# Will this change to a Trainium2 kernel pass its check?

The kernel runs 3 model parts in a row (ditl, santa, persimmon) on the 8 cores of one Trainium2 chip. It is written with Tile and Bass and kept as a source tree under src/, which a build step joins into one file. The check builds it, runs it in the instruction-level simulator with the race detector on, and compares the outputs with a reference. The source before the change passes.

## The change

~~~diff
--- a/src/persimmon/layer.py
+++ b/src/persimmon/layer.py
@@ -58,8 +58,15 @@
             values.sums(env, m, s, spread.pop())
     return step
 def collect(env):
-    m, steps = env.persimmon, (values.groups, values.mixes, lambda *args: None)
-    return lambda s, t: steps[t](env, m, s)
+    m = env.persimmon
+    def step(s, t):
+        if t in (0, 0.5, 1):
+            values.part(env, m, s, int(2 * t))
+        if t == 1:
+            values.weighted(env, m, s)
+        if t == 1.5:
+            values.mixes(env, m, s)
+    return step
 def mix(env, cc, slot):
     exchange.gather(cc, slot, env.persimmon.mixes[:], env.persimmon.mix[:], "R p k t -> S p R k t")
 def output(env, slot):
--- a/src/persimmon/values.py
+++ b/src/persimmon/values.py
@@ -2,7 +2,7 @@
 def sums(env, m, s, ready):
     nc, c, a = env.nc, env.consts, env.arena
     nc.tensor.wait_ge(s.dve.sem, ready)
-    ps, turned = a.bank(0), a.bank(2).bitcast(BF16)[0:64, 0:192]
+    ps, turned = a.bank(2), a.bank(3).bitcast(BF16)[0:64, 0:192]
     for h in range(4):
         nc.tensor.transpose(turned[:, 48 * h : 48 * h + 48], m.v[:, h, :], c.ident[0:48, 0:48])
     for i in range(9):
@@ -17,7 +17,7 @@
     by_pair = lambda ap: ap.rearrange("p (b h) -> p b h", h=4)
     s.dve.up(nc.vector.tensor_tensor(out=by_pair(m.vp[:]), in0=by_head(turned), in1=by_pair(m.vp[:]), op=MUL))
     s.free(s.pe, m.v, m.px, c.ident, c.ones)
-    s.free(s.dve, m.rec, m.vp, *a.banks(0, 2))
+    s.free(s.dve, m.rec, m.vp, *a.banks(2))
 def part(env, m, s, j):
     nc, o, v = env.nc, env.arena.bank(1), env.stream.get(f"c_v{j}")
     for g in range(8 * j, 8 * j + 8):
@@ -26,10 +26,8 @@
             last = nc.tensor.matmul(o[:, 16 * g : 16 * g + 16], v[:, g % 8, i * 128 : (i + 1) * 128], rhs, start=i == 0, stop=i == 3)
     s.pe.up(last)
     s.free(s.pe, v, m.px, env.arena.psum[1])
-def groups(env, m, s):
+def weighted(env, m, s):
     nc, o = env.nc, env.arena.bank(1)
-    for j in range(3):
-        part(env, m, s, j)
     nc.vector.wait_ge(s.pe.sem, s.pe.n)
     for rows in (slice(0, 64), slice(64, 128)):
         src = o[rows, 0:384].rearrange("p (g k n) -> p g k n", k=2, n=8)[:, :, rows.start // 64, :]
@@ -39,7 +37,7 @@
     s.free(s.dve, m.rec, m.vp, m.u, *env.arena.banks(0))
     m.mixed = s.dve.n
 def mixes(env, m, s):
-    nc, c, out = env.nc, env.consts, env.arena.bank(3)[:, 0:96]
+    nc, c, out = env.nc, env.consts, env.arena.bank(0)[:, 0:96]
     nc.tensor.wait_ge(s.dve.sem, m.mixed)
     for pair in range(2):
         for h in range(2):
@@ -48,5 +46,5 @@
     nc.scalar.wait_ge(s.pe.sem, s.pe.up(last))
     s.act.up(nc.scalar.copy(m.mix[:].rearrange("p r b -> p (r b)"), out))
     s.free(s.pe, m.u, c.stack)
-    s.free(s.act, m.mix, *env.arena.banks(2))
+    s.free(s.act, m.mix, *env.arena.banks(0))
 
--- a/src/santa/ffn.py
+++ b/src/santa/ffn.py
@@ -60,6 +60,8 @@
             def matmuls(bank):
                 for k in range(cfg.HID):
                     last = nc.tensor.matmul(bank, hids[k // 2][:, k % 2, t * 128 : (t + 1) * 128], ws[k // 2][:, k % 2, nb * 512 : (nb + 1) * 512], start=k == 0, stop=k == cfg.HID - 1)
+                    if between and k == 3:
+                        between(s, t - 0.5)
                 return last
             groups.run(matmuls, (nc.scalar, s.act, lambda bank: [nc.scalar.copy(part[:, t, :], bank)]))
             s.free(s.act, a.psum[groups.banks[t % 2]])
@@ -75,13 +77,11 @@
     fold, ps, cols = env.consts.fold[:].rearrange("p t f -> p (t f)"), a.bank(b), slice(512 * pair, 512 * pair + 512)
     zs, y, x1 = [getattr(m, f"z{nb}") for nb in nbs], (m.ya, m.yb)[pair] if g else getattr(m, f"yo{nbs[0]}"), (m.x10, m.x11)[g]
     rows = slice(0, 128) if len(nbs) == 2 else slice(64 * (nbs[0] // 2), 64 * (nbs[0] // 2) + 64)
-    if len(nbs) == 2:
-        nc.tensor.matmul(ps, m.zeros[:], env.consts.blocks[0:1].rearrange("p b f -> p (b f)"), start=True, stop=False, skip_group_check=True)
     for t in range(3):
         f = fold[:, 48 * t : min(48 * t + 64, 144)]
         for nb, z in zip(nbs, zs):
             at = 64 * (nb // 2)
-            last = nc.tensor.matmul(ps[at : at + f.shape[1]], f, z[:, t, :], start=t == 0 and len(nbs) == 1, stop=t == 2, skip_group_check=True)
+            last = nc.tensor.matmul(ps[at : at + f.shape[1]], f, z[:, t, :], start=t == 0, stop=t == 2, skip_group_check=True)
     if go:
         env.stream.go(nc.tensor)
     nc.vector.wait_ge(s.pe.sem, s.pe.up(last))
@@ -91,7 +91,7 @@
         nc.vector.wait_ge(s.dve.sem, n)
         s.dve.up(nc.vector.bn_stats(out=stats[rows, 6 * pair : 6 * pair + 6], in_=y[rows]))
         s.free(s.dve, stats)
-    s.free(s.pe, *zs, env.consts.fold, *((m.zeros, env.consts.blocks) if len(nbs) == 2 else ()))
+    s.free(s.pe, *zs, env.consts.fold)
     s.free(s.dve, y, x1)
     return [y[64 * (nb // 2) : 64 * (nb // 2) + 48] for nb in nbs]
 
--- a/src/santa/layer.py
+++ b/src/santa/layer.py
@@ -31,6 +31,7 @@
         qkv.keys_values(env, m)
         exchange.settle(env, m.xt1)
         exchange.gather(cc, 1, m.kvs[:], m.kv[:], "R p k t -> S p R k t")
+        exchange.settle(env, m.kv)
         exchange.gather(cc, 2, m.xs0[:], m.xt0[:], "R p k i -> S p R k i")
         out.load(env, m)
         persimmon.load(env)
@@ -153,13 +154,16 @@
                     g(s, t) if callable(g) else g.get(t, lambda s: None)(s)
             return f
         down(env, cc, 0, 0, 2, 1, persimmon.score(env))
-        down(env, cc, 1, 0, 1, 2, steps({2: total((4,), 0, (0,), 4)}, persimmon.weigh(env)))
+        down(env, cc, 1, 0, 1, 2, steps({2: total((4, 5), 0, (0, 2), 4)}, persimmon.weigh(env)))
+        exchange.to_core_0(env, cc, *ready)
+        ready.clear()
+        for nb in (0, 2):
+            store(env, 0, nb)
         def go(env):
+            exchange.to_core_0(env, cc, *ready)
             persimmon.mix(env, cc, 3)
-            exchange.to_core_0(env, cc, *ready)
-            for nb in (0, 2, 1):
-                store(env, 0, nb)
-        down(env, cc, 2, 0, 3, 3, steps(persimmon.collect(env), {0: total((5,), 0, (2,), 5), 1: total((6,), 0, (1,), 4)}), go, last=True)
+            store(env, 0, 1)
+        down(env, cc, 2, 0, 3, 3, steps(persimmon.collect(env), {0: total((6,), 0, (1,), 5)}), go, last=True)
         late = [persimmon.output(env, 7)]
         warm.up(env, 4, 2, 0)
         late += add_up(env, (8,), 0, (3,), 1, 5, go=True)
~~~

## Review

Nothing has been printed yet. The change touches down and add_up in src/santa/ffn.py, and the exchange and store calls in src/santa/layer.py. What stands in src/santa/layer.py between the load of persimmon and the calls of down?

~~~text
$ cat -n src/santa/layer.py | sed -n '1,80p'
1	from src.common import exchange, warm
2	from src.common.section import section
3	from src.common.types import ALL
4	from src.ditl import layer as ditl
5	from src.persimmon import layer as persimmon
6	from src.persimmon import weights as persimmon_weights
7	from src.santa import attention, ffn, fold, ln, out, plan, qkv, weights
8	def load(env):
9	    env.santa = env.arena.table("b", plan.TABLE)
10	    env.pack_b = fold.load(env, env.santa)
11	    out.build(env, env.santa)
12	    env.stream.pause()
13	    persimmon_weights.keys(env, (1, 2))
14	def early(env):
15	    nc, m = env.nc, env.santa
16	    env.pack_b.turn(nc, env.arena.bank(3), env.consts.ident)
17	    fold.bias(env, m)
18	def give(cc, slot, m, g, i):
19	    nb = out.ORDER[i]
20	    zs = [getattr(m, f"zo{g}{n}")[:] for n in out.ORDER[i - 1 : i + 1]] if i % 2 else None
21	    exchange.scatter(cc, slot + i // 2, getattr(m, f"zo{g}{nb}")[:], getattr(m, f"po{g}{nb}")[:], "R (S i) t f -> S (R i) t f", i=16, wait=i % 2 == 1, acquire=zs)
22	def attention_half(env):
23	    tc, m, x, c = env.tc, env.santa, env.ditl.y, env.consts
24	    landing = [m.xs0[:], m.xs1[:], m.kvs[:]] + [getattr(m, f"zo1{n}")[:] for n in range(4)]
25	    with tc.collective(replica_groups=ALL, shared_outs=landing, sems=5) as cc:
26	        warm.up(env, 2, 7)
27	        ln.first(env, m, x)
28	        exchange.gather(cc, 0, m.xs1[:], m.xt1[:], "R p k i -> S p R k i")
29	        env.pack_b.out(env.nc, m.cols[:], "b_q", "b_m")
30	        fold.bias_out(env, m)
31	        qkv.keys_values(env, m)
32	        exchange.settle(env, m.xt1)
33	        exchange.gather(cc, 1, m.kvs[:], m.kv[:], "R p k t -> S p R k t")
34	        exchange.gather(cc, 2, m.xs0[:], m.xt0[:], "R p k i -> S p R k i")
35	        out.load(env, m)
36	        persimmon.load(env)
37	        env.stream.behind(m.xt0, m.kv)
38	        weights.out(env)
39	        persimmon_weights.keys(env, (0,))
40	        persimmon.turn_keys(env, range(4, 12), 0)
41	        warm.up(env, 12, 3, 1)
42	        qkv.later(env, m)
43	        attention.run(env, m, out.Products(env, m, 1, (1, 3, 5)))
44	        for i in range(4):
45	            give(cc, 3, m, 1, i)
46	        env.stream.behind(*(getattr(m, f"po1{n}") for n in range(4)))
47	        weights.down(env, (0,))
48	    at = {name: env.pack_b.at[name][0] for name in env.pack_b.at}
49	    env.b_up, gains = at["b_up"], (at["g_m"], at["b_m"])
50	    landing = [getattr(m, f"zo0{n}")[:] for n in range(4)] + [m.h2s1a[:], m.h2s1b[:], m.h2s0[:], env.y0_all[:, :, :]]
51	    with tc.collective(replica_groups=ALL, shared_outs=landing, sems=6) as cc:
52	        rest, one, two = out.Products(env, m, 0, (6, 7)), ln.Second(env, m, 1, c.power3), ln.Second(env, m, 0, c.power4)
53	        out.sums(env, m, 1, 0, x, 1)
54	        with section(env, "b_ln2", 0) as s:
55	            out.add(env, m, s, 1, 1, x)
56	            one.spread(s)
57	            turns = iter((2, 2, 2, 0))
58	            one.level(s, lambda: rest.run(s, next(turns), dve=False))
59	            env.nc.tensor.wait_ge(s.dve.sem, s.dve.n)
60	            one.turn(s, gains)
61	            s.free(s.dve, *env.arena.banks(0))
62	            s.free(s.act, m.cols, *env.arena.banks(2))
63	            rest.free_own(s)
64	        exchange.gather(cc, 2, m.h2s1a[:], m.h21a[:], "R p k i -> S p R k i")
65	        exchange.settle(env, m.h21a)
66	        exchange.gather(cc, 5, m.h2s1b[:], m.h21b[:], "R p k i -> S p R k i")
67	        out.products(env, rest, 6, 1, (4, 5, 6, 7))
68	        persimmon.coefficients(env)
69	        persimmon.turn_keys(env, range(4), 0, (0, 1))
70	        out.add_bias(env, m, 1, 2, hold_pool=True)
71	        for i in range(4):
72	            give(cc, 0, m, 0, i)
73	        env.stream.behind(*(getattr(m, f"po0{n}") for n in range(4)))
74	        weights.down(env, range(1, 4))
75	        warm.up(env, 8, 7, 0)
76	        ffn.up_first(env, m, env.b_up)
77	        env.stream.pause()
78	        out.sums(env, m, 0, 0, x, 0)
79	        ditl.finish(env, cc, 4)
80	        with section(env, "b_ln2b", 1) as s:
~~~

The lines 1 to 80 of src/santa/layer.py show five gathers: slots 0, 1 and 2 in the first collective, slots 2 and 5 in the second. What do the lines after them say of down, store, total, ready and add_up?

~~~text
$ cat -n src/santa/layer.py | sed -n '80,159p'
80	        with section(env, "b_ln2b", 1) as s:
81	            out.add(env, m, s, 0, 1, x)
82	            two.spread(s)
83	        ffn.up(env, m, 1, 2, env.b_up, {1: two.level})
84	        env.stream.pause()
85	        with section(env, "b_ln2c", 1) as s:
86	            two.turn(s, gains)
87	            s.free(s.dve, m.cols, *env.arena.banks(0))
88	            s.free(s.act, m.cols, *env.arena.banks(2))
89	        exchange.gather(cc, 3, m.h2s0[:], m.h20[:], "R p k i -> S p R k i")
90	        ffn.up(env, m, 1, 3, env.b_up)
91	        env.stream.pause()
92	        out.add_bias(env, m, 0, 4)
93	def down(env, cc, slot, g, nb, i, between=None, then=None, last=False):
94	    m = env.santa
95	    part = ffn.down(env, m, g, nb, i, between)
96	    if then:
97	        then(env)
98	    exchange.scatter(cc, slot, getattr(m, f"z{nb}")[:], part[:], "R (S i) t f -> S (R i) t f", i=16)
99	    if not last:
100	        env.stream.sent(part)
101	def add_up(env, slots, g, nbs, which, b, go=False):
102	    with section(env, f"b_sum{g}{nbs[0]}", which) as s:
103	        return sends(env, slots, g, nbs, ffn.add_up(env, env.santa, s, g, nbs, b, env.persimmon.work if g else None, go))
104	def sends(env, slots, g, nbs, ys):
105	    return [(slot, [env.y1[g][nb][r] for r in range(8)], y, env.y1[g][nb]) for slot, nb, y in zip(slots, nbs, ys)]
106	def store(env, g, nb):
107	    cols = slice(nb * 512, (nb + 1) * 512)
108	    with exchange.on_core_0(env):
109	        env.nc.sync.dma_start(out=env.outs[1][384 * g : 384 * g + 384, cols].rearrange("(r i) f -> r i f", i=48), in_=env.y1[g][nb])
110	def block_1(env):
111	    tc, m, stream = env.tc, env.santa, env.stream
112	    with tc.collective(replica_groups=ALL, shared_outs=[m.z0[:], m.z1[:], m.z2[:], m.z3[:]], sems=4) as cc:
113	        for i, nb in enumerate(out.ORDER):
114	            down(env, cc, i, 1, nb, i)
115	            ditl.store(env, i)
116	            if i:
117	                persimmon.load_projection(env, i - 1)
118	        ffn.up(env, m, 0, 0, env.b_up)
119	        stream.pause()
120	        ditl.store(env, 4)
121	        env.later += add_up(env, (1, 5), 1, (0, 2), 1, 6)
122	def block_0(env):
123	    tc, m, c, stream = env.tc, env.santa, env.persimmon, env.stream
124	    ready = []
125	    def total(slot, g, nbs, b, stats=None):
126	        return lambda s: ready.extend(sends(env, slot, g, nbs, ffn.add_up(env, m, s, g, nbs, b, stats)))
127	    with tc.collective(replica_groups=ALL, shared_outs=[c.hp[:], c.hs[:], c.xr[:], env.y1[1][:, :, :, :], m.z0[:]], sems=8) as cc:
128	        ffn.up(env, m, 0, 1, env.b_up, {1: total((2, 6), 1, (1, 3), 7, c.work)})
129	        stream.pause()
130	        ditl.store(env, 5)
131	        persimmon.load_values(env, (0,))
132	        ffn.up(env, m, 0, 2, env.b_up, {0: persimmon.level(env), 1: persimmon.norm(env)})
133	        stream.pause()
134	        persimmon.share(env, cc, 0, 7)
135	        exchange.to_core_0(env, cc, *env.later, *ready)
136	        ffn.up(env, m, 0, 3, env.b_up)
137	        stream.pause()
138	        stream.behind(c.h, c.hp)
139	        persimmon.load_values(env, (1, 2))
140	        persimmon.load_output(env)
141	        store(env, 1, 0)
142	        store(env, 1, 2)
143	        down(env, cc, 3, 0, 0, 0, persimmon.project(env), persimmon.rotate)
144	        persimmon.share_rows(env, cc, 4)
145	        store(env, 1, 1)
146	        store(env, 1, 3)
147	    landing = [m.z1[:], m.z2[:], m.z3[:], c.mixes[:], c.ys[:], env.y1[0][:, :, :, :]]
148	    with tc.collective(replica_groups=ALL, shared_outs=landing, sems=9) as cc:
149	        ready.clear()
150	        def steps(*fs):
151	            def f(s, t):
152	                for g in fs:
153	                    g(s, t) if callable(g) else g.get(t, lambda s: None)(s)
154	            return f
155	        down(env, cc, 0, 0, 2, 1, persimmon.score(env))
156	        down(env, cc, 1, 0, 1, 2, steps({2: total((4,), 0, (0,), 4)}, persimmon.weigh(env)))
157	        def go(env):
158	            persimmon.mix(env, cc, 3)
159	            exchange.to_core_0(env, cc, *ready)
~~~

In what order does src/santa/ffn.py run the matmuls, the between step and the total products, and on which banks?

~~~text
$ cat -n src/santa/ffn.py | sed -n '1,80p'
1	from src.common.groups import Groups
2	from src.common.section import section
3	from src.common.types import ACT, ADD
4	from src.santa import config as cfg
5	FIRST, SECOND = [*range(0, 5), *range(8, 13)], [*range(5, 8), *range(13, 16)]
6	def moving(m, g, k):
7	    if not g:
8	        return m.h2s0[:, :, k, :]
9	    return m.h2s1a[:, :, FIRST.index(k), :] if k in FIRST else m.h2s1b[:, :, SECOND.index(k), :]
10	def tokens(m, g):
11	    return (m.h2s1a, m.h2s1b) if g else (m.h2s0,)
12	def w_up(env):
13	    return [env.stream.get(f"b_up{j}") for j in range(4)]
14	def weights(env, n, k):
15	    return w_up(env)[k // 4][:, k % 4, n * 128 : (n + 1) * 128]
16	def up_first(env, m, bias):
17	    nc, a = env.nc, env.arena
18	    with section(env, "b_up1", 0) as s:
19	        for ks in (FIRST, SECOND):
20	            for n in range(4):
21	                for k in ks:
22	                    last = nc.tensor.matmul(a.bank(4 + n)[:, 0:384], weights(env, n, k), moving(m, 1, k), start=k == FIRST[0], stop=k == SECOND[-1])
23	                if ks is SECOND:
24	                    nc.scalar.wait_ge(s.pe.sem, s.pe.up(last))
25	                    s.act.up(gelu(env, m, s, 1, n, a.bank(4 + n), bias))
26	                    s.free(s.act, *a.banks(4 + n))
27	                    if n % 2:
28	                        s.free(s.act, getattr(m, f"hid1{n // 2}"))
29	        env.stream.go(nc.tensor)
30	        s.free(s.pe, m.h2s1a, m.h2s1b, *w_up(env))
31	        s.free(s.act, m.cols)
32	def gelu(env, m, s, g, n, bank, bias):
33	    out = getattr(m, f"hid{g}{n // 2}")[:, n % 2, :].rearrange("p (t s i) -> p s t i", t=3, s=8)
34	    return env.nc.scalar.activation(out, bank[:, 0:384].rearrange("p (s t i) -> p s t i", s=8, t=3), ACT.Gelu_apprx_tanh, bias=m.cols[:, bias + n : bias + n + 1])
35	def up(env, m, g, part, bias, steps={}):
36	    nc, a = env.nc, env.arena
37	    with section(env, f"b_up{g}{part}", part % 2) as s:
38	        groups = Groups(env, s, (4, 5))
39	        for n in (2 * part, 2 * part + 1):
40	            if n % 2 in steps:
41	                steps[n % 2](s)
42	            def matmuls(bank):
43	                for k in range(cfg.KT):
44	                    last = nc.tensor.matmul(bank[:, 0:384], weights(env, n, k), moving(m, g, k), start=k == 0, stop=k == cfg.KT - 1)
45	                return last
46	            groups.run(matmuls, (nc.scalar, s.act, lambda bank: [gelu(env, m, s, g, n, bank, bias)]))
47	            s.free(s.act, a.psum[4 + n % 2])
48	        if g == 0 and part == 3:
49	            nc.scalar.preload_act_table(ACT.Exp)
50	        env.stream.go(nc.tensor)
51	        s.free(s.pe, *tokens(m, g), *w_up(env))
52	        s.free(s.act, getattr(m, f"hid{g}{part}"), m.cols)
53	def down(env, m, g, nb, i, between=None):
54	    nc, a, hids = env.nc, env.arena, [getattr(m, f"hid{g}{i}") for i in range(4)]
55	    part = getattr(m, f"part{g}{nb % (4, 3)[g]}")
56	    ws = [env.stream.get(f"b_down{j}") for j in range(4)]
57	    with section(env, f"b_down{g}{nb}", i % 2) as s:
58	        groups = Groups(env, s, (6, 7) if i % 2 == 0 else (7, 6))
59	        for t in range(3):
60	            def matmuls(bank):
61	                for k in range(cfg.HID):
62	                    last = nc.tensor.matmul(bank, hids[k // 2][:, k % 2, t * 128 : (t + 1) * 128], ws[k // 2][:, k % 2, nb * 512 : (nb + 1) * 512], start=k == 0, stop=k == cfg.HID - 1)
63	                return last
64	            groups.run(matmuls, (nc.scalar, s.act, lambda bank: [nc.scalar.copy(part[:, t, :], bank)]))
65	            s.free(s.act, a.psum[groups.banks[t % 2]])
66	            out = s.act.n
67	            if between:
68	                between(s, t)
69	        env.stream.go(nc.tensor)
70	        s.free(s.pe, *hids, *ws)
71	        s.free(s.act, part, at=out)
72	    return part
73	def add_up(env, m, s, g, nbs, b, stats=None, go=False):
74	    nc, a, pair = env.nc, env.arena, nbs[0] % 2
75	    fold, ps, cols = env.consts.fold[:].rearrange("p t f -> p (t f)"), a.bank(b), slice(512 * pair, 512 * pair + 512)
76	    zs, y, x1 = [getattr(m, f"z{nb}") for nb in nbs], (m.ya, m.yb)[pair] if g else getattr(m, f"yo{nbs[0]}"), (m.x10, m.x11)[g]
77	    rows = slice(0, 128) if len(nbs) == 2 else slice(64 * (nbs[0] // 2), 64 * (nbs[0] // 2) + 64)
78	    if len(nbs) == 2:
79	        nc.tensor.matmul(ps, m.zeros[:], env.consts.blocks[0:1].rearrange("p b f -> p (b f)"), start=True, stop=False, skip_group_check=True)
80	    for t in range(3):
~~~

The printed lines show total on banks 7 and 4, the down products on banks 6 and 7, and between called with whole t. Hazards: half steps in the step functions; the dropped zeros product (start on a shared bank); banks 0, 2 and 3 in values; slot and settle order; bounds of yo0. Which steps do the step functions of src/persimmon/layer.py take?

~~~text
$ cat -n src/persimmon/layer.py | sed -n '1,80p'
1	from src.common import consts, exchange
2	from src.persimmon import keys, ln, out, plan, prepare, proj, scores, softmax, values, weights
3	from src.persimmon import rotate as turns
4	def load(env):
5	    m = env.persimmon = env.arena.table("c", plan.TABLE)
6	    prepare.load(env, m)
7	def coefficients(env):
8	    for t in (env.santa.ya, env.santa.yb, env.persimmon.work):
9	        env.nc.gpsimd.memset(t[:], 1.0)
10	    prepare.coefficients(env, env.persimmon)
11	    consts.ready_pool(env)
12	def turn_keys(env, ns, which, banks=(6, 7, 4, 5)):
13	    keys.turn(env, env.persimmon, ns, which, banks)
14	def load_projection(env, i):
15	    weights.projection(env, i)
16	def load_values(env, js):
17	    weights.values(env, js)
18	def load_output(env):
19	    weights.out(env)
20	def level(env):
21	    m = env.santa
22	    return lambda s: ln.level(env, env.persimmon, s, (m.ya, m.yb), m.pairs32)
23	def norm(env):
24	    return lambda s: ln.run(env, env.persimmon, s)
25	def share(env, cc, slot, slot2):
26	    m = env.persimmon
27	    exchange.scatter(cc, slot, m.hp[:], m.h[:].rearrange("p k t -> p (k t)"), "R (S i) f -> S (R i) f", i=16)
28	    exchange.gather(cc, slot2, m.hs[:].rearrange("p k t -> p (k t)"), m.hp[112:128, :], "R i f -> S (R i) f")
29	def share_rows(env, cc, slot):
30	    m, ys = env.persimmon, (env.santa.ya, env.santa.yb)
31	    exchange.from_core_7(env, cc, slot, m.xr[:], lambda r: ys[r // 2 % 2][64 * (r // 4) : 64 * (r // 4) + 48, (r % 2) * 256 : (r % 2 + 1) * 256])
32	    out.base(env, m)
33	def project(env):
34	    return lambda s, t: proj.run(env, env.persimmon, s) if t == 0 else None
35	def rotate(env):
36	    turns.run(env, env.persimmon)
37	def score(env):
38	    m, placed = env.persimmon, []
39	    def step(s, t):
40	        if t == 1:
41	            placed.append(turns.place(env, m, s))
42	            s.free(s.act, m.qm)
43	        if t == 2:
44	            placed.pop()()
45	            for j in range(3):
46	                scores.part(env, m, s, j)
47	            scores.free(env, m, s, 0, 2)
48	            env.nc.vector.wait_ge(s.dve.sem, s.dve.n)
49	            softmax.maxima(env, m, s)
50	    return step
51	def weigh(env):
52	    m, spread = env.persimmon, []
53	    def step(s, t):
54	        if t == 0:
55	            softmax.exponents(env, m, s)
56	            spread.append(softmax.spread(env, m, s))
57	        if t == 2:
58	            values.sums(env, m, s, spread.pop())
59	    return step
60	def collect(env):
61	    m, steps = env.persimmon, (values.groups, values.mixes, lambda *args: None)
62	    return lambda s, t: steps[t](env, m, s)
63	def mix(env, cc, slot):
64	    exchange.gather(cc, slot, env.persimmon.mixes[:], env.persimmon.mix[:], "R p k t -> S p R k t")
65	def output(env, slot):
66	    m = env.persimmon
67	    out.run(env, m)
68	    return slot, [m.ys[:, r, :] for r in range(8)], m.y[:], m.ys[:]
69	def finish(env):
70	    with exchange.on_core_0(env):
71	        env.nc.sync.dma_start(out=env.outs[2][:, :], in_=env.persimmon.ys[:].rearrange("p r f -> p (r f)"))
~~~

Line 64 of src/santa/ffn.py runs matmuls and a copy through groups.run, and the change puts between inside matmuls. Which counts does Groups take before and after it calls matmuls?

~~~text
$ cat -n src/common/groups.py | sed -n '1,60p'
1	class Groups:
2	    def __init__(self, env, s, banks):
3	        self.env, self.s, self.banks, self.at = env, s, banks, 0
4	        self.freed = {b: None for b in banks}
5	    def run(self, matmuls, *outs):
6	        b = self.banks[self.at % len(self.banks)]
7	        self.at += 1
8	        for count, n in self.freed[b] or ():
9	            self.env.nc.tensor.wait_ge(count.sem, n)
10	        bank = self.env.arena.bank(b)
11	        n = self.s.pe.up(matmuls(bank))
12	        self.freed[b] = []
13	        for engine, count, f in outs:
14	            engine.wait_ge(self.s.pe.sem, n)
15	            for inst in f(bank):
16	                count.up(inst)
17	            self.freed[b].append((count, count.n))
18	        return bank
~~~

The change moves the banks of sums and mixes. What does the whole of src/persimmon/values.py read and write before the change?

~~~text
$ cat -n src/persimmon/values.py | sed -n '1,60p'
1	from src.common.types import ADD, BF16, MUL
2	def sums(env, m, s, ready):
3	    nc, c, a = env.nc, env.consts, env.arena
4	    nc.tensor.wait_ge(s.dve.sem, ready)
5	    ps, turned = a.bank(0), a.bank(2).bitcast(BF16)[0:64, 0:192]
6	    for h in range(4):
7	        nc.tensor.transpose(turned[:, 48 * h : 48 * h + 48], m.v[:, h, :], c.ident[0:48, 0:48])
8	    for i in range(9):
9	        nc.tensor.matmul(ps[:, 0:192].rearrange("p (g n) -> p g n", n=8), c.ones[:], m.px[:, :, i, :], start=i == 0, stop=i == 8)
10	    last = nc.tensor.matmul(ps[:, 192:384].rearrange("p (g n) -> p g n", n=8), c.ones[:], m.px[:, :, 8, :], start=False, stop=True, skip_group_check=True)
11	    nc.vector.wait_ge(s.pe.sem, s.pe.up(last))
12	    n = s.dve.up(nc.vector.reciprocal(m.rec[:], ps[:, 0:192]))
13	    nc.vector.wait_ge(s.dve.sem, n)
14	    n = s.dve.up(nc.vector.tensor_tensor(out=m.vp[:], in0=ps[0:64, 192:384], in1=m.rec[0:64], op=MUL))
15	    nc.vector.wait_ge(s.dve.sem, n)
16	    by_head = lambda ap: ap.rearrange("p (h b) -> p b h", h=4)
17	    by_pair = lambda ap: ap.rearrange("p (b h) -> p b h", h=4)
18	    s.dve.up(nc.vector.tensor_tensor(out=by_pair(m.vp[:]), in0=by_head(turned), in1=by_pair(m.vp[:]), op=MUL))
19	    s.free(s.pe, m.v, m.px, c.ident, c.ones)
20	    s.free(s.dve, m.rec, m.vp, *a.banks(0, 2))
21	def part(env, m, s, j):
22	    nc, o, v = env.nc, env.arena.bank(1), env.stream.get(f"c_v{j}")
23	    for g in range(8 * j, 8 * j + 8):
24	        for i in range(4):
25	            rhs = m.px[:, g, 2 * i : 2 * i + 2, :].rearrange("p k n -> p (k n)")
26	            last = nc.tensor.matmul(o[:, 16 * g : 16 * g + 16], v[:, g % 8, i * 128 : (i + 1) * 128], rhs, start=i == 0, stop=i == 3)
27	    s.pe.up(last)
28	    s.free(s.pe, v, m.px, env.arena.psum[1])
29	def groups(env, m, s):
30	    nc, o = env.nc, env.arena.bank(1)
31	    for j in range(3):
32	        part(env, m, s, j)
33	    nc.vector.wait_ge(s.pe.sem, s.pe.n)
34	    for rows in (slice(0, 64), slice(64, 128)):
35	        src = o[rows, 0:384].rearrange("p (g k n) -> p g k n", k=2, n=8)[:, :, rows.start // 64, :]
36	        s.dve.up(nc.vector.tensor_tensor(out=m.u[rows].rearrange("p (g n) -> p g n", n=8), in0=src, in1=m.rec[rows].rearrange("p (g n) -> p g n", n=8), op=MUL))
37	    nc.vector.wait_ge(s.dve.sem, s.dve.n)
38	    s.dve.up(nc.vector.tensor_tensor(out=m.u[0:64], in0=m.u[0:64], in1=m.vp[:], op=ADD))
39	    s.free(s.dve, m.rec, m.vp, m.u, *env.arena.banks(0))
40	    m.mixed = s.dve.n
41	def mixes(env, m, s):
42	    nc, c, out = env.nc, env.consts, env.arena.bank(3)[:, 0:96]
43	    nc.tensor.wait_ge(s.dve.sem, m.mixed)
44	    for pair in range(2):
45	        for h in range(2):
46	            at = 2 * pair + h
47	            last = nc.tensor.matmul(out[64 * h : 64 * h + 64, 48 * pair : 48 * pair + 48], c.stack[:], m.u[:, at:192:4], start=True, stop=True)
48	    nc.scalar.wait_ge(s.pe.sem, s.pe.up(last))
49	    s.act.up(nc.scalar.copy(m.mix[:].rearrange("p r b -> p (r b)"), out))
50	    s.free(s.pe, m.u, c.stack)
51	    s.free(s.act, m.mix, *env.arena.banks(2))
~~~

The lines read answer: project, score and weigh compare t with whole numbers, collect before the change indexes a tuple by t, Groups takes its pe count after matmuls returns, and mixes frees banks(2). Every place of settle matters, as kv becomes a third settled tile. Which banks share a PSUM tensor, where is settled made, and who else uses settle?

~~~text
$ grep -rnE 'settle|shared_outs|env\.sems|def banks|def bank\b|psum' src
src/ditl/layer.py:29:    with env.tc.collective(replica_groups=ALL, shared_outs=landing, sems=7) as cc:
src/common/section.py:20:    s = Section(env.sems[which], done)
src/common/arena.py:10:        pairs = [nc.alloc_psum_tensor(f"pair{i}", [P, 2, BANK], F32) for i in range(2)]
src/common/arena.py:11:        self.psum = [pairs[0], pairs[0], pairs[1], pairs[1], *(nc.alloc_psum_tensor(f"bank{i}", [P, 1, BANK], F32) for i in range(4, 8))]
src/common/arena.py:23:    def bank(self, i, n=1):
src/common/arena.py:24:        return self.psum[i][:, :, :] if n == 2 else self.psum[i][:, i % 2 if i < 4 else 0, :]
src/common/arena.py:25:    def banks(self, *which):
src/common/arena.py:26:        return list({id(self.psum[i]): self.psum[i] for i in which}.values())
src/common/env.py:7:        self.settled = tc.alloc_semaphore("settled")
src/common/exchange.py:18:def settle(env, source):
src/common/exchange.py:20:    with env.tc.tile_critical(name="settle", done={(env.settled, 1): [source[:]]}):
src/common/exchange.py:22:        pool.nop().then_inc(env.settled, 1)
src/santa/layer.py:25:    with tc.collective(replica_groups=ALL, shared_outs=landing, sems=5) as cc:
src/santa/layer.py:32:        exchange.settle(env, m.xt1)
src/santa/layer.py:51:    with tc.collective(replica_groups=ALL, shared_outs=landing, sems=6) as cc:
src/santa/layer.py:65:        exchange.settle(env, m.h21a)
src/santa/layer.py:112:    with tc.collective(replica_groups=ALL, shared_outs=[m.z0[:], m.z1[:], m.z2[:], m.z3[:]], sems=4) as cc:
src/santa/layer.py:127:    with tc.collective(replica_groups=ALL, shared_outs=[c.hp[:], c.hs[:], c.xr[:], env.y1[1][:, :, :, :], m.z0[:]], sems=8) as cc:
src/santa/layer.py:148:    with tc.collective(replica_groups=ALL, shared_outs=landing, sems=9) as cc:
src/santa/ffn.py:47:            s.free(s.act, a.psum[4 + n % 2])
src/santa/ffn.py:65:            s.free(s.act, a.psum[groups.banks[t % 2]])
src/santa/out.py:42:                s.free(count, self.env.arena.psum[b], at=value)
src/persimmon/values.py:28:    s.free(s.pe, v, m.px, env.arena.psum[1])
~~~

That grep shows settle called at src/santa/layer.py lines 32 and 65 before the change, and arena.py line 11 holding banks 0 and 1 in one pair and 2 and 3 in another. yo0 is to take rows 0 to 127, and m.zeros loses its readers in add_up. Where does the table of src/santa/plan.py place yo0, yo2, zeros and kv, and with which shapes?

~~~text
$ cat -n src/santa/plan.py | sed -n '1,80p'
1	from src.common.types import BF16, F32, KB
2	A = 4 * KB
3	T = A + 196 * KB
4	SLOTS = [A + (100 + 8 * i) * KB for i in range(12)]
5	TABLE = {
6	    "wf": ([128, 8, 512], BF16, A + 44 * KB),
7	    "ga": ([128, 2, 2, 8], BF16, A + 58 * KB + 512),
8	    "ga32": ([128, 2, 2, 8], F32, A + 58 * KB + 576),
9	    "fold": ([128, 2, 256], F32, A + 59 * KB),
10	    "rows": ([44, 128], BF16, A + 43 * KB),
11	    "cols": ([128, 44], F32, T + 6688),
12	    "bias": ([128, 4], F32, T + 6880),
13	    "work": ([128, 64], F32, A + 8 * KB),
14	    "brow": ([128, 1024], BF16, A),
15	    "xn": ([128, 1024], BF16, A + 6 * KB),
16	    **{f"xt{g}": ([128, 8, 48], BF16, A + 40 * KB + 768 * g) for g in range(2)},
17	    "xs0": ([128, 8, 8, 48], BF16, A + 12 * KB),
18	    "xs1": ([128, 8, 8, 48], BF16, A + 18 * KB),
19	    "kv": ([128, 2, 96], BF16, A + 42 * KB),
20	    "kvs": ([128, 8, 2, 96], BF16, A + 64 * KB),
21	    "q": ([128, 2, 768], BF16, A + 28 * KB),
22	    "kt": ([128, 768], BF16, A + 31 * KB),
23	    "vt": ([128, 768], BF16, A + 32 * KB + 512),
24	    "v": ([128, 6, 128], BF16, A + 34 * KB),
25	    "p": ([128, 3, 768], BF16, A + 18 * KB),
26	    "pt": ([128, 2, 768], BF16, A + 24 * KB),
27	    "mixq": ([128, 2, 128], BF16, A + 67 * KB),
28	    "nm": ([128, 12], F32, A + 67 * KB + 512),
29	    "sums": ([128, 12], F32, A + 67 * KB + 576),
30	    "rec": ([128, 12], F32, A + 67 * KB + 640),
31	    "mix0": ([128, 2, 384], BF16, A + 3 * KB + 512),
32	    "mix1": ([128, 2, 384], BF16, A + 2 * KB),
33	    "pairs32": ([128, 128], F32, A + 27 * KB),
34	    "pairs16": ([128, 128], BF16, A + 27 * KB + 512),
35	    "zeros": ([1, 128], BF16, A + 27 * KB + 768),
36	    **{f"po1{i}": ([128, 3, 512], BF16, SLOTS[5 + i // 2] + i % 2 * 3 * KB) for i in range(4)},
37	    **{f"po0{i}": ([128, 3, 512], BF16, A + (18, 21, 28, 31)[i] * KB) for i in range(4)},
38	    **{f"zo{g}{i}": ([128, 3, 512], BF16, SLOTS[8 + 2 * g + i // 2] + i % 2 * 3 * KB) for g in range(2) for i in range(4)},
39	    "x11": ([128, 1024], F32, A + 12 * KB),
40	    "x10": ([128, 1024], F32, A + 16 * KB),
41	    "xn21": ([128, 1024], BF16, A + 36 * KB),
42	    "xn20": ([128, 1024], BF16, A + 2 * KB),
43	    "h21a": ([128, 10, 48], BF16, A + 24 * KB),
44	    "h21b": ([128, 6, 48], BF16, A + 24 * KB + 960),
45	    "h20": ([128, 16, 48], BF16, A + 25 * KB + 512),
46	    "h2s1a": ([128, 8, 10, 48], BF16, A + 40 * KB),
47	    "h2s1b": ([128, 8, 6, 48], BF16, A + 47 * KB + 512),
48	    "h2s0": ([128, 8, 16, 48], BF16, A + 52 * KB),
49	    **{f"hid{g}{i}": ([128, 2, 384], BF16, A + (28 + 6 * g) * KB + 1536 * i) for g in range(2) for i in range(4)},
50	    **{f"part1{i}": ([128, 3, 512], BF16, (A + 20 * KB, SLOTS[11], SLOTS[11] + 3 * KB)[i]) for i in range(3)},
51	    **{f"part0{i}": ([128, 3, 512], BF16, A + (52 + 3 * i) * KB) for i in range(4)},
52	    **{f"z{i}": ([128, 3, 512], BF16, A + (64 + 3 * i) * KB) for i in range(4)},
53	    "ya": ([128, 512], BF16, A + 5 * KB),
54	    "yb": ([128, 512], BF16, A + 6 * KB),
55	    **{f"yo{i}": ([128, 512], BF16, A + (24 + i) * KB) for i in range(4)},
56	}
~~~

The dropped product opened the whole bank with start before the products of the two halves. Which lines of docs tell whether a start flag clears the whole bank or the written partitions only?

~~~text
$ grep -rnE 'start=|start flag|pending|has_written|zero region|accumulation group|skip_group_check' docs
(library or docs, not printed)
~~~

The pending question on has_written is which partitions a start clears. The earlier search pointed to docs/trainium-docs/memories/02-psum.md, lines 105 to 164. Does the page tell the simulator's rule and how open groups in one bank behave?

~~~text
$ cat -n docs/trainium-docs/memories/02-psum.md | sed -n '104,175p'
(library or docs, not printed)
~~~

The psum page models bits by bank and 32-row quadrant, so both halves at rows 0 and 64 are independent. The change moves parts 1 and 2 after the write of yo1. Do px, v, rec, vp, u and mix of the persimmon table share bytes with yo0, yo1, z2 or x10?

~~~text
$ cat -n src/persimmon/plan.py | sed -n '1,60p'
1	from src.common.types import BF16, F32, KB
2	A = 4 * KB
3	T = A + 196 * KB
4	TABLE = {
5	    "xn": ([128, 1024], BF16, A + 34 * KB),
6	    "h": ([128, 16, 48], BF16, A + 38 * KB),
7	    "hs": ([128, 16, 48], BF16, A + 40 * KB),
8	    "hp": ([128, 768], BF16, A + 41 * KB + 512),
9	    "t": ([128, 768], F32, A),
10	    "qkv": ([48, 2, 4, 64], F32, A),
11	    "qd": ([48, 4, 2, 64], BF16, A + 3 * KB),
12	    "v": ([48, 4, 64], BF16, A + 39 * KB + 512),
13	    "rot": ([48, 2, 4, 64], F32, A + 26 * KB),
14	    "t2": ([48, 2, 4, 64], F32, A + 10 * KB),
15	    "sel": ([128, 192, 8], F32, A + 40 * KB),
16	    "px": ([128, 24, 9, 8], BF16, A + 46 * KB),
17	    "rec": ([128, 192], F32, A + 50 * KB),
18	    "u": ([128, 192], BF16, A + 51 * KB),
19	    "vp": ([64, 192], F32, A + 34 * KB),
20	    "mixes": ([128, 8, 2, 48], BF16, A + 36 * KB + 512),
21	    "ys": ([48, 8, 256], BF16, A + 20 * KB),
22	    "bias": ([48, 3, 256], BF16, T),
23	    "base": ([48, 256], F32, T + 1536),
24	    "xr": ([48, 256], BF16, T + 2560),
25	    "bo": ([48, 256], BF16, T + 3072),
26	    "y": ([48, 256], BF16, T + 2560),
27	    "qm": ([128, 24, 2, 8], BF16, T + 4096),
28	    "s9": ([128, 24, 9], F32, T + 4864),
29	    "p9": ([128, 24, 9], BF16, T + 5728),
30	    "e9": ([128, 24, 9], F32, A + 34 * KB + 768),
31	    "small": ([128, 4, 32], F32, A + 35 * KB + 608),
32	    "mix": ([128, 2, 48], BF16, A + 9 * KB + 256),
33	    "gb": ([128, 2, 16], BF16, A + 9 * KB + 448),
34	    "gains": ([48, 2, 64], BF16, A + 9 * KB + 512),
35	    "angle": ([48, 2, 16], BF16, A + 9 * KB + 768),
36	    "cf": ([48, 2, 64], F32, T + 3584),
37	    "sf": ([48, 2, 32], F32, A + 8 * KB + 512),
38	    "work": ([128, 32], F32, A + 8 * KB + 768),
39	    "power": ([128, 2], F32, T + 6912 + 160),
40	    "ss": ([48, 24], F32, A + 9 * KB),
41	    "newc": ([48, 2, 4, 16], F32, T + 6176),
42	}
~~~

Those lines place px, rec, u, vp, v and mix outside A+24 to A+26 KB, where yo0 and yo1 lie. zeros loses its readers in add_up, and x10 is read on all rows. Which engine sets zeros in src/santa/out.py, and which rows of x10 does that file write?

~~~text
$ cat -n src/santa/out.py | sed -n '1,80p'
1	from src.common import bias
2	from src.common.section import section
3	from src.common.types import ADD
4	ORDER = (0, 2, 1, 3)
5	def load(env, m):
6	    halves = [env.ins[name][h : h + 1024] for name in ("santa_b_o", "santa_b_down") for h in (0, 1024)]
7	    bias.load(env.nc.sync, m.brow, halves)
8	def build(env, m):
9	    nc, c = env.nc, env.consts
10	    nc.vector.memset(m.zeros[:], 0.0)
11	    for lo in (0, 64):
12	        rows = slice(lo, lo + 64)
13	        wide = lambda t: t[rows, rows].unsqueeze(1).broadcast_to([64, 2, 64])
14	        nc.vector.tensor_scalar_mul(m.pairs32[rows].rearrange("p (b f) -> p b f", b=2), wide(c.ident32), 0.5)
15	        nc.vector.tensor_copy(m.pairs16[rows].rearrange("p (b f) -> p b f", b=2), wide(c.ident))
16	class Products:
17	    def __init__(self, env, m, g, banks):
18	        self.env, self.m, self.g, self.banks, self.at, self.busy = env, m, g, banks, 0, {}
19	    def run(self, s, n, dve=True):
20	        nc, m, g, w, mix = self.env.nc, self.m, self.g, self.env.stream.get("b_o"), (self.m.mix0, self.m.mix1)[self.g]
21	        for _ in range(n):
22	            nb, j, b = ORDER[self.at // 3], self.at % 3, self.banks[self.at % len(self.banks)]
23	            count, value, before = self.busy.get(b, (None, 0, None))
24	            if before is s:
25	                nc.tensor.wait_ge(count.sem, value)
26	            bank, part = self.env.arena.bank(b), getattr(m, f"po{g}{nb}")
27	            for h in range(2):
28	                last = nc.tensor.matmul(bank, mix[:, h, 128 * j : 128 * j + 128], w[:, h, 512 * nb : 512 * nb + 512], start=h == 0, stop=h == 1)
29	            eng, count, copy = ((nc.scalar, s.act, nc.scalar.copy), (nc.vector, s.dve, nc.vector.tensor_copy))[self.at % 2 and dve]
30	            eng.wait_ge(s.pe.sem, s.pe.up(last))
31	            self.busy[b] = (count, count.up(copy(part[:, j, :], bank)), s)
32	            s.free(count, part)
33	            self.at += 1
34	        s.free(s.pe, mix, w)
35	    def free(self, s):
36	        for count in (s.act, s.dve):
37	            s.free(count, *self.env.arena.banks(*self.banks))
38	    def free_own(self, s):
39	        for b in self.banks:
40	            count, value, section = self.busy.get(b, (None, 0, None))
41	            if section is s:
42	                s.free(count, self.env.arena.psum[b], at=value)
43	def products(env, p, n, which, banks):
44	    p.banks = banks
45	    with section(env, "b_out", which) as s:
46	        p.run(s, n)
47	        p.free_own(s)
48	def add(env, m, s, g, pair, x):
49	    nc, c, b = env.nc, env.consts, 4 + 2 * (1 - g) + pair
50	    ps, own, cols = env.arena.bank(b), slice(64 * g, 64 * g + 64), slice(512 * pair, 512 * pair + 512)
51	    nc.tensor.matmul(ps, m.pairs16[own], x[own, cols], start=True, stop=False, skip_group_check=True)
52	    halves = [(h, slice(64 * h, 64 * h + 48)) for h in range(2)]
53	    for h, rows in halves:
54	        nc.tensor.matmul(ps[rows], c.ones[32 * h : 32 * h + 1, 0:48], m.brow[32 * h : 32 * h + 1, cols], start=False, stop=False, skip_group_check=True)
55	    zs = [getattr(m, f"zo{g}{pair + 2 * h}") for h in range(2)]
56	    for t in range(3):
57	        for h, rows in halves:
58	            last = nc.tensor.matmul(ps[rows], c.fold[:, t, :], zs[h][:, t, :], start=False, stop=t == 2, skip_group_check=True)
59	    nc.vector.wait_ge(s.pe.sem, s.pe.up(last))
60	    n = s.dve.up(nc.vector.bn_stats(out=work(m, g)[:, 6 * pair : 6 * pair + 6], in_=ps))
61	    nc.scalar.wait_ge(s.dve.sem, n)
62	    x1 = (m.x10, m.x11)[g]
63	    s.act.up(nc.scalar.copy(x1[:, cols], ps))
64	    s.free(s.pe, m.pairs16, x, m.brow, c.ones, c.fold, *zs)
65	    s.free(s.dve, m.work)
66	    s.free(s.act, x1, *env.arena.banks(b))
67	def work(m, g):
68	    return m.work[:, 32 * g : 32 * g + 32]
69	def sums(env, m, g, pair, x, which):
70	    with section(env, "b_x1", which) as s:
71	        add(env, m, s, g, pair, x)
72	def add_bias(env, m, g, first, hold_pool=False):
73	    nc, a, c, x1 = env.nc, env.arena, env.consts, (m.x10, m.x11)[g]
74	    with section(env, "b_bd", 0) as s:
75	        for pair in range(2):
76	            b, cols = first + pair, slice(512 * pair, 512 * pair + 512)
77	            for h in range(2):
78	                p = slice(64 + 32 * h, 65 + 32 * h)
79	                last = nc.tensor.matmul(a.bank(b)[64 * h : 64 * h + 64], c.ones[p, 0:64], m.brow[p, cols], start=True, stop=True)
80	            nc.vector.wait_ge(s.pe.sem, s.pe.up(last))
~~~

out.py writes every row of x10 and sets zeros on the vector engine. The lines read do not show a rule about stores between sends. Does the check confirm that the changed kernel passes?

## Verdict

1. The change spreads the value parts over half steps, moves PSUM banks, drops the zeros product, pairs z0 with z2, reorders sends and adds settle(kv).
2. Start flags weigh most. The zeros product opened the bank; now each half starts itself. 02-psum.md limits a start to one bank and its 32-row quadrants, and rows 0-63 and 64-127 share none. Step t=0 writes all 128 rows, so the add reads written rows.
3. Half steps: score, weigh and project compare whole t. Groups.run raises pe after matmuls returns. Parts use bank 1, mixes bank 0, down banks 6 and 7. weighted waits for pe, mixes for m.mixed. Copies on ACT follow in order.
4. Frees: sums releases pair 1, holding banks 2 and 3; the next section releases pair 0 by pe, dve and act.
5. Bytes: yo0 and yo1 lie at A+24 to A+26 KB; px, rec, u, vp, v, mix and hid0 lie elsewhere. x10 is written on all rows.
6. Order: z2 is sent on slot 0 before the section that reads it, z1 on slot 1 before the section of the last down, which reads it; no cycle was found. After settle(kv), behind follows.
7. Open, weighed as small: no line read states the rule for stores of y1 between sends, or for SP order.

Forecast: passes.

## The check

~~~text
tile_stack_ditl_santa_persimmon.py: 50 modules, 2120 lines
Relative error of output 0 in the simulator: 2.430e-03
Relative error of output 1 in the simulator: 4.882e-03
Relative error of output 2 in the simulator: 5.131e-03
1 passed
~~~

## What the pass rests on

The check confirmed that the changed kernel passes, with output 1 at 4.882e-03. The change replaced the zero product over the whole bank by one start flag per half. What does the check print when the half at row 64 loses its start flag and the half at row 0 keeps it?

In add_up of src/santa/ffn.py the start flag at t == 0 of each half clears the written bits of its own 32-row quadrants in the bank. With the zero product gone, nothing else there clears them for rows 64 to 127. Without the flag on the second half, its first product should be added onto what the earlier products, for example those of ffn.up on bank 4, left in these rows. skip_group_check silences the group check, so the sums of column blocks 2 and 3 should come out wrong without an error.

~~~diff
--- a/src/santa/ffn.py
+++ b/src/santa/ffn.py
@@ -81,7 +81,7 @@
         f = fold[:, 48 * t : min(48 * t + 64, 144)]
         for nb, z in zip(nbs, zs):
             at = 64 * (nb // 2)
-            last = nc.tensor.matmul(ps[at : at + f.shape[1]], f, z[:, t, :], start=t == 0, stop=t == 2, skip_group_check=True)
+            last = nc.tensor.matmul(ps[at : at + f.shape[1]], f, z[:, t, :], start=t == 0 and nb == nbs[0], stop=t == 2, skip_group_check=True)
     if go:
         env.stream.go(nc.tensor)
     nc.vector.wait_ge(s.pe.sem, s.pe.up(last))
~~~

Wrong values: the build and the run finish without a race or a deadlock, and the comparison with the reference fails on output 1, likely on output 2 as well, because stale bank data is added in rows 64 to 127.

~~~text
tile_stack_ditl_santa_persimmon.py: 50 modules, 2120 lines
Relative error of output 0 in the simulator: 2.430e-03
Relative error of output 1 in the simulator: 2.286e-01
Relative error of output 2 in the simulator: 1.207e-01
E   AssertionError: relative error 2.285879e-01 > 2e-2 in output 1
E   assert 0.22858794930229268 < 0.02
1 failed
~~~

## Why

In add_up of src/santa/ffn.py the change drops the zero product that opened the bank for a pair of column blocks; the first product of each half, at rows 0 and 64, now carries its own start flag. By docs/trainium-docs/memories/02-psum.md a matmul with start=True clears the written bits, not the data, of the whole bank in the 32-partition quadrants that its output touches, so neither half clears the bits of the other. The changed kernel passed; without the flag on the second half, output 1 failed at 2.286e-01. The runs do not isolate the half steps, the moved banks, the reordered sends or the added settle. In these runs, paired sums held where start flags covered the rows of both halves before they accumulated, and failed where rows 64 to 127 had none.

Read before the verdict: src/santa/layer.py:1-80, src/santa/layer.py:80-159, src/santa/ffn.py:1-80, src/persimmon/layer.py:1-80, src/common/groups.py:1-60, src/persimmon/values.py:1-60, src/santa/plan.py:1-80, docs/trainium-docs/memories/02-psum.md:104-175, src/persimmon/plan.py:1-60, src/santa/out.py:1-80.
